# Will this change to a Trainium2 kernel pass its check?

The kernel runs 3 model parts in a row (pythia1b, helium, granmoe) on the 8 cores of one Trainium2 chip. It is written with Tile and Bass and kept as a source tree under src/, which a build step joins into one file. The check builds it, runs it in the instruction-level simulator with the race detector on, and compares the outputs with a reference. The source before the change passes.

## The change

~~~diff
--- a/src/common/rows.py
+++ b/src/common/rows.py
@@ -10,12 +10,17 @@
     there = evacuate.copy(k, nc.vector, bank, done, out, src)
     s.frees(done, *(own[j] for j in which))
     s.frees(there, rows)
-def send(k, dst, src, cols=slice(0, 256)):
-    k.x.send_home(dst[:, :, :, :], lambda r: [(dst[:, t, r, cols], src[:, t, 0, cols]) for t in range(2)])
+def send(k, dst, src):
+    k.x.send_home(dst[:, :, :, :], lambda r: [(dst[:, t, r, :], src[:, t, 0, :]) for t in range(2)])
 def send_tiles(k, rows):
     k.x.send_home(rows[:], lambda r: [(rows[:, t, j, r], rows[:, t, j, 0]) for t in range(2) for j in range(2)])
 def store(k, engines, stores):
     for _ in k.x.at_home(*engines):
         for queue, rows, out in stores:
-            queue.dma_start(out=out.rearrange("(t p) n -> p t n", p=Q), in_=rows)
+            if len(rows.shape) == 3 and len(out.shape) == 2:
+                out = out.rearrange("(t p) n -> p t n", p=Q)
+            queue.dma_start(out=out, in_=rows)
+def halves(queues, tensors, out):
+    tiles = out.rearrange("(t p) (r j f) -> t p r j f", p=Q, j=2, f=P)
+    return [(queues[t], rows[:, t], tiles[t, :, :, j]) for j, rows in enumerate(tensors) for t in range(2)]
 
--- a/src/granmoe/norm.py
+++ b/src/granmoe/norm.py
@@ -1,26 +1,12 @@
 from src.common import rms, setup
 from src.common.names import ACT, ALU
-from src.common.order import wait
 from src.granmoe.config import EPS, K, ROWS
-from src.helium.config import LAST
 def rows(k, s):
-    nc, p, he = k.nc, k.gr, k.he
+    nc, p = k.nc, k.gr
     nc.scalar.preload_act_table(ACT.Sqrt)
-    bank = k.banks.next(s)
-    wait(nc.tensor, bank.free)
-    out = bank.f[:, 0:K * ROWS]
-    for r in range(8):
-        nc.tensor.matmul(out, lhsT=k.use(k.ident)[:], rhs=he.last_recv[:, r, :, :], start=r == 0, stop=False, skip_group_check=True)
-    for j in range(2):
-        inst = nc.tensor.matmul(out.rearrange("p (r j t) -> p r j t", r=4, j=2)[:, :, j, :], lhsT=k.ident[:], rhs=k.py.y[j][:, 0:4, LAST], start=False, stop=j == 1, skip_group_check=True)
-    done = k.pe.up(inst)
-    wait(nc.vector, done)
-    bank.free = there = k.dve.up(nc.vector.tensor_copy(out=p.y1[:], in_=out))
-    wait(nc.scalar, there)
     squared = k.act.up(nc.scalar.activation(out=p.sq[:], in_=p.y1[:], func=ACT.Square))
     gain = setup.columns(k, "granmoe_g_a", K).unsqueeze(2).to_broadcast([128, K, ROWS])
-    h = k.dve.up(nc.vector.tensor_tensor(out=p.h[:], in0=p.y1[:], in1=gain, op=ALU.mult), after=there)
-    s.frees(done, he.last_recv, *k.py.y)
+    h = k.dve.up(nc.vector.tensor_tensor(out=p.h[:], in0=p.y1[:], in1=gain, op=ALU.mult))
     s.frees(h, p.y1, p.h)
     s.frees(squared, p.y1)
     return h, squared
--- a/src/granmoe/plan.py
+++ b/src/granmoe/plan.py
@@ -13,7 +13,7 @@
         self.keys = [a("hm", 3072 * j, f"g_keys{j}", [P, 24, 64], BF, (8, 9)) for j in range(3)]
         self.v = [a("att", 5376 + 3072 * j, f"g_v{j}", [P, 24, 64], BF, (5, 10)) for j in range(3)]
         self.kt = a("early", 0, "g_kt", [P, PAIRS, KEYS], BF, (9, 10))
-        self.y1 = a("early", 14336, "g_y1", [P, K, ROWS], BF, (10, 11))
+        self.y1 = a("small", 0, "g_y1", [P, K, ROWS], BF, (0, 11))
         self.sq = a("early", 14720, "g_sq", [P, K, ROWS], BF, (10, 10))
         self.h = a("early", 15104, "g_h", [P, K, ROWS], BF, (10, 10))
         self.root = a("early", 15488, "g_root", [P, ROWS], F32, (10, 10))
--- a/src/helium/down.py
+++ b/src/helium/down.py
@@ -1,17 +1,14 @@
-from src.common import evacuate, matmul
+from src.common import matmul
 from src.common.names import ALU, P
 from src.common.order import wait
-from src.helium.config import FF, LAST, ROWS
+from src.helium.config import FF, ROWS
 def tile(k, s, d):
     nc, p = k.nc, k.he
     bank = k.banks.next(s)
     pairs = [(p.w_down[f // 2][0:n, f % 2, d * P:(d + 1) * P], p.hid[f][0:n]) for f, n in enumerate(FF)]
-    done = ready = matmul.group(k, bank, bank.f[:, 0:ROWS], pairs)
-    if d < 8:
-        ready = evacuate.copy(k, nc.scalar, bank, done, p.last[:, d, :], bank.f[:, LAST])
-        s.frees(ready, p.last)
+    done = matmul.group(k, bank, bank.f[:, 0:ROWS], pairs)
     row, part = k.py.y[d % 2], p.part[d // 8]
-    wait(nc.vector, ready)
+    wait(nc.vector, done)
     bank.free = k.dve.up(nc.vector.scalar_tensor_tensor(out=part[:, d % 8, :], in0=row[:, d // 2, :], scalar=0.125, in1=bank.f[:, 0:ROWS], op0=ALU.mult, op1=ALU.add))
     s.frees(bank.free, part, row)
     return done
--- a/src/helium/plan.py
+++ b/src/helium/plan.py
@@ -18,8 +18,6 @@
         self.hid = [a("hid", 384 * f, f"h_hid{f}", [P, ROWS], BF, (8, 9)) for f in range(len(FF))]
         self.part = [a("part", 6144 + 3072 * j, f"h_part{j}", [P, 8, ROWS], BF, (9, 10)) for j in range(2)]
         self.recv = [a("late", 3072 * j, f"h_recv{j}", [P, 8, ROWS], BF, (9, 11)) for j in range(2)]
-        self.last = a("small", 11520, "last_part", [P, 8, 24], BF, (9, 10))
-        self.last_recv = a("small", 0, "last_recv", [P, 8, 8, 24], BF, (0, 10))
         self.own = [a("small", 7680 + 384 * j, f"h_own{j}", [P, ROWS], BF, (10, 11)) for j in range(2)]
         self.rows = a("mlp", 8192, "h_rows", [96, 2, 2, 8, P], BF, (10, 11))
 
--- a/src/pythia1b/plan.py
+++ b/src/pythia1b/plan.py
@@ -36,6 +36,6 @@
         self.y = [a("late", 6144 + 3072 * j, f"y{j}", [P, 8, HALF], BF, (0, 10)) for j in range(2)]
         self.own = [[a("small", 6144 + 768 * (1 - h) + 384 * j, f"own{h}{j}", [P, HALF], BF, (5, 11)) for j in range(2)] for h in range(2)]
         self.acc = a("small", 9472, "acc", [P, HALF], F32, (6, 6))
-        self.rows = [a("mlp", 16384, "rows0", [Q, 2, 8, 256], BF, (10, 11)), a("small", 8448, "rows1", [Q, 2, 1, 256], BF, (6, 11))]
+        self.rows = [[a("mlp", 16384 + 4096 * j, f"rows0{j}", [Q, 2, 8, P], BF, (10, 11)) for j in range(2)], a("small", 8448, "rows1", [Q, 2, 1, 256], BF, (6, 11))]
         self.late_rows = k.nc.dram_tensor("late_rows", [Q, 2, 8, 256], BF)
 
--- a/src/schedule.py
+++ b/src/schedule.py
@@ -7,6 +7,7 @@
 from src.granmoe import rotation, scores as granmoe_scores
 from src.granmoe.plan import Plan as GranmoePlan
 from src.helium import down as helium_down, fold as helium_fold, gate, load as helium_load, norm as helium_norm
+from src.helium.config import LAST
 from src.helium.plan import Plan as HeliumPlan
 from src.pythia1b import down, fold, load, mix, norm, project, scores, tables, up
 from src.pythia1b.config import EARLY, LATE
@@ -16,7 +17,7 @@
     k = Kernel(tc, ins, outs)
     setup.place(k)
     k.py, k.he, k.gr = PythiaPlan(k), HeliumPlan(k), GranmoePlan(k)
-    targets = [*k.py.recv[LATE], *k.py.recv[EARLY], *k.py.y, k.he.last_recv, *k.he.recv, k.gr.recv, k.he.rows, k.py.rows[EARLY]]
+    targets = [*k.py.recv[LATE], *k.py.recv[EARLY], *k.py.y, k.gr.y1, *k.he.recv, k.gr.recv, k.he.rows, *k.py.rows[EARLY]]
     with tc.manual_schedule():
         k.nc.gpsimd.memset(k.gr.recv[:], 0.0)
         k.x = Exchange(k, [t[:] for t in targets] + [k.py.late_rows[:, :, :, :]], 17)
@@ -104,7 +105,6 @@
     with Section(k) as s:
         down.tiles(k, s, EARLY, EVEN[5:6])
         helium_down.tiles(k, s, range(8))
-    k.x.send(k.he.last_recv[:], k.he.last[:], repeat="R p d t -> S p R d t")
     k.x.scatter_parts(k.he.recv[0][:], k.he.part[0][:])
     with Section(k) as s:
         helium_down.tiles(k, s, range(8, 16))
@@ -113,50 +113,49 @@
 def granmoe(k):
     p, he = k.py, k.he
     with Section(k) as s:
-        down.tiles(k, s, EARLY, EVEN[6:])
+        down.tiles(k, s, EARLY, EVEN[6:7])
+        helium_fold.tile(k, s, 0)
+        down.tiles(k, s, EARLY, EVEN[7:])
+    k.x.send(k.gr.y1[:], he.own[0][:, LAST], repeat="R p t -> S p R t")
+    k.x.scatter_parts(p.recv[EARLY][0][:], p.part[EARLY][0][:])
     out = k.outs[0]
     rows.store(k, [ENG.SP], [(k.nc.sync, p.rows[LATE][:, :, 0], out[192:384, 0:256]),
                             (k.nc.sync, p.late_rows[:, :, 1:8].rearrange("p t r f -> p t (r f)"), out[192:384, 256:])])
     with Section(k) as s:
+        down.tiles(k, s, EARLY, ODD[:4])
+        h, squared = granmoe_norm.rows(k, s)
+        root = granmoe_norm.root(k, s, squared)
+        there = granmoe_project.emit(k, s, h, root)
+        down.tiles(k, s, EARLY, ODD[4:5])
+        new, _ = granmoe_project.turn(k, s, there)
+        down.tiles(k, s, EARLY, ODD[5:])
         helium_fold.arrived(k, s)
-    k.x.scatter_parts(p.recv[EARLY][0][:], p.part[EARLY][0][:])
+    k.x.scatter_parts(p.recv[EARLY][1][:], p.part[EARLY][1][:])
     with Section(k) as s:
         keys.pairs(k, s, range(12))
-        down.tiles(k, s, EARLY, ODD[:5])
-        folded = [helium_fold.tile(k, s, j) for j in range(2)]
-        h, squared = granmoe_norm.rows(k, s)
-        down.tiles(k, s, EARLY, ODD[5:6])
-        root = granmoe_norm.root(k, s, squared)
-        there = granmoe_project.emit(k, s, h, root)
-        rows.turn(k, s, he.own, (0, 1), he.rows, he.rows[:, :, :, 0], *folded)
-        down.tiles(k, s, EARLY, ODD[6:7])
+        there = granmoe_scores.emit(k, s)
+        folded = helium_fold.tile(k, s, 1)
+        rows.turn(k, s, he.own, (0, 1), he.rows, he.rows[:, :, :, 0], folded)
     rows.send_tiles(k, he.rows)
     with Section(k) as s:
-        new, _ = granmoe_project.turn(k, s, there)
-        down.tiles(k, s, EARLY, ODD[7:8])
-    k.x.scatter_parts(p.recv[EARLY][1][:], p.part[EARLY][1][:])
-    with Section(k) as s:
-        there = granmoe_scores.emit(k, s)
         folded = fold.tile(k, s, EARLY, 0)
-        warm.fill(k, s, 10)
         there = granmoe_mix.turn(k, s, there)
-        rows.turn(k, s, p.own[EARLY], (0,), p.rows[EARLY], p.rows[EARLY][:, :, 0, 0:128], folded)
-    rows.send(k, p.rows[EARLY], p.rows[EARLY], slice(0, 128))
+        rows.turn(k, s, p.own[EARLY], (0,), p.rows[EARLY][0], p.rows[EARLY][0][:, :, 0], folded)
+    rows.send(k, p.rows[EARLY][0], p.rows[EARLY][0])
     with Section(k) as s:
         there = granmoe_mix.values(k, s, there, new)
-        warm.fill(k, s, 5)
+        folded = fold.tile(k, s, EARLY, 1)
         output.project(k, s, there)
     output.send(k)
+    with Section(k) as s:
+        rows.turn(k, s, p.own[EARLY], (1,), p.rows[EARLY][1], p.rows[EARLY][1][:, :, 0], folded)
+    rows.send(k, p.rows[EARLY][1], p.rows[EARLY][1])
 def ends(k):
     p = k.py
     with Section(k) as s:
-        folded = fold.tile(k, s, EARLY, 1)
-        rows.turn(k, s, p.own[EARLY], (1,), p.rows[EARLY], p.rows[EARLY][:, :, 0, 128:256], folded)
-    rows.send(k, p.rows[EARLY], p.rows[EARLY], slice(128, 256))
-    with Section(k) as s:
-        warm.fill(k, s, 16)
+        warm.fill(k, s, 24)
         output.finish(k, s)
     k.nc.scalar.dma_start(out=k.outs[2][:, :], in_=k.gr.rows[:])
     rows.store(k, [ENG.SP], [(k.nc.sync, k.he.rows[:].rearrange("p t j r f -> p t (j r f)"), k.outs[1][:, :]),
-                            (k.nc.sync, p.rows[EARLY][:].rearrange("p t r f -> p t (r f)"), k.outs[0][0:192, :])])
+                            *rows.halves([k.nc.sync] * 2, p.rows[EARLY], k.outs[0][0:192, :])])
 
~~~

## Review

The diff moves the Granmoe input g_y1 into the exchange targets, removes last_recv, and reorders granmoe() in src/schedule.py. Which order do the parts and their first sections have at the start of the unchanged schedule, and which names does it import?

~~~text
$ cat -n src/schedule.py | sed -n '1,80p'
1	from src.common import rows, setup, warm
2	from src.common.exchange import Exchange
3	from src.common.kernel import Kernel
4	from src.common.names import ACT, ENG
5	from src.common.order import Section, wait
6	from src.granmoe import keys, load as granmoe_load, mix as granmoe_mix, norm as granmoe_norm, output, project as granmoe_project
7	from src.granmoe import rotation, scores as granmoe_scores
8	from src.granmoe.plan import Plan as GranmoePlan
9	from src.helium import down as helium_down, fold as helium_fold, gate, load as helium_load, norm as helium_norm
10	from src.helium.plan import Plan as HeliumPlan
11	from src.pythia1b import down, fold, load, mix, norm, project, scores, tables, up
12	from src.pythia1b.config import EARLY, LATE
13	from src.pythia1b.plan import Plan as PythiaPlan
14	EVEN, ODD = range(0, 16, 2), range(1, 16, 2)
15	def run(tc, ins, outs):
16	    k = Kernel(tc, ins, outs)
17	    setup.place(k)
18	    k.py, k.he, k.gr = PythiaPlan(k), HeliumPlan(k), GranmoePlan(k)
19	    targets = [*k.py.recv[LATE], *k.py.recv[EARLY], *k.py.y, k.he.last_recv, *k.he.recv, k.gr.recv, k.he.rows, k.py.rows[EARLY]]
20	    with tc.manual_schedule():
21	        k.nc.gpsimd.memset(k.gr.recv[:], 0.0)
22	        k.x = Exchange(k, [t[:] for t in targets] + [k.py.late_rows[:, :, :, :]], 17)
23	        first_rows(k)
24	        attention_and_late_rows(k)
25	        late_exchange(k)
26	        helium(k)
27	        granmoe(k)
28	        ends(k)
29	        k.x.close()
30	    k.arena.close()
31	def first_rows(k):
32	    weights = load.weights(k)
33	    setup.early(k)
34	    with Section(k) as s:
35	        load.rows(k, s)
36	        k.nc.scalar.preload_act_table(ACT.Sqrt)
37	        k.stream.batch(s, k.small[0], k.vectors[0].loads(), k.nc.scalar)
38	        k.stream.batch(s, k.small[1], k.vectors[1].loads(), k.nc.sync)
39	        k.stream.run(s, weights[:8])
40	        k.stream.batch(s, k.small[5], load.angles(k) + granmoe_load.angles(k), k.nc.sync)
41	        k.stream.run(s, weights[8:])
42	        norm.emit(k, s)
43	    load.residual(k)
44	    project.emit(k)
45	    rotation.emit(k)
46	def attention_and_late_rows(k):
47	    p = k.py
48	    with Section(k) as s:
49	        k.stream.run(s, helium_load.gate_up(k, 0))
50	        scores.emit(k, s)
51	        up.tiles(k, s, LATE, (0, 1, 2))
52	        mix.turn(k, s, LATE)
53	        up.tiles(k, s, LATE, (3,))
54	        mix.values(k, s, LATE)
55	        up.tiles(k, s, LATE, (4,))
56	        mix.turn(k, s, EARLY)
57	        up.tiles(k, s, LATE, (5,))
58	        mix.values(k, s, EARLY)
59	        up.tiles(k, s, LATE, (6, 7))
60	        s.frees(k.mark["scores"], p.q, p.k)
61	    with Section(k) as s:
62	        tables.residual(k, s)
63	    for j, which in enumerate((EVEN, ODD)):
64	        with Section(k) as s:
65	            down.tiles(k, s, LATE, which)
66	        k.x.scatter_parts(p.recv[LATE][j][:], p.part[LATE][j][:])
67	def late_exchange(k):
68	    p = k.py
69	    with Section(k) as s:
70	        up.tiles(k, s, EARLY, (0,))
71	        wait(k.nc.vector, k.mark["hid", EARLY, 0])
72	        fold.tile_on_dve(k, s, LATE, 0)
73	        up.tiles(k, s, EARLY, (1, 2, 3, 4))
74	    k.x.gather_tiles(p.y[0][:], p.own[LATE][0][:])
75	    with Section(k) as s:
76	        fold.tile(k, s, LATE, 1)
77	    k.x.gather_tiles(p.y[1][:], p.own[LATE][1][:])
78	    with Section(k) as s:
79	        up.tiles(k, s, EARLY, (5, 6))
80	        wait(k.nc.sync, k.mark["hid", EARLY, 6])
~~~

Lines 15 to 30 show the Exchange taking its targets and the count 17, and line 21 a memset of k.gr.recv ahead of it. The order of granmoe() lies beyond line 80. Exchange from line 22 leads into its import path: how are order, semaphores, receiving calls and the count 17 handled there?

~~~text
$ cat -n src/common/exchange.py | sed -n '1,80p'
1	from concourse import bass
2	from concourse.replica_groups import get_cc_xor_peer_info
3	from src.common.names import CORES, ENG
4	ALL = [list(range(CORES))]
5	ARMS = 128
6	class Exchange:
7	    def __init__(self, k, targets, slots):
8	        self.k = k
9	        self.guard = k.tc.collective(replica_groups=ALL, shared_outs=targets, sems=slots)
10	        self.cc = self.guard.__enter__()
11	        self.slot = 0
12	    def close(self):
13	        self.guard.__exit__(None, None, None)
14	    def send(self, dst, src, **pattern):
15	        sem = self.cc.sems[self.slot]
16	        self.slot += 1
17	        inc = self.cc.remote_dma_broadcast_einops(dst, src, remote_sem=sem, **pattern)
18	        self.cc.wait_inc(sem, inc, acquire=[dst])
19	    def scatter_parts(self, dst, src):
20	        self.send(dst, src, rearrange="R p S t -> S p R t")
21	    def gather_tiles(self, dst, src):
22	        self.send(dst, src, repeat="R p t -> S p R t")
23	    def send_home(self, whole, pairs):
24	        sem = self.cc.sems[self.slot]
25	        self.slot += 1
26	        for arm in self.k.tc.SwitchCoreId([ENG.Pool], n=ARMS):
27	            rank = arm.logical % CORES
28	            if rank:
29	                peer = get_cc_xor_peer_info(arm.logical, rank)
30	                to = dict(rid=peer.peer_routing_id, pnc=peer.peer_pid, write_sem=sem.sem)
31	                pieces = [([bass.Src(src)], [bass.Dst(dst, **to)]) for dst, src in pairs(rank)]
32	                self.cc.remote_dma_fused([bass.RemoteDMATransfer(dma_engine_mask=peer.peer_dma_mask, pieces=pieces)])
33	            else:
34	                masks = (get_cc_xor_peer_info(arm.logical + r, r).peer_dma_mask for r in range(1, CORES))
35	                self.cc.wait_inc(sem, sum(mask.bit_count() for mask in masks), acquire=[whole])
36	    def at_home(self, *engines):
37	        for arm in self.k.tc.SwitchCoreId(engines, n=ARMS):
38	            if arm.logical % CORES == 0:
39	                yield
~~~

Lines 14 to 35 answer that each exchange takes the next semaphore slot; send issues its send and then a wait_inc that acquires the destination; send_home sends on Pool per rank, except rank 0, whose arm has the wait_inc instead. The constructor takes 17 as slots. Now back to the schedule hunks: in the unchanged order, which sections, sends and stores surround the moved folds and rows?

~~~text
$ cat -n src/schedule.py | sed -n '80,159p'
80	        wait(k.nc.sync, k.mark["hid", EARLY, 6])
81	        k.stream.run(s, helium_load.gate_up(k, 1))
82	        up.tiles(k, s, EARLY, (7,))
83	        rows.turn(k, s, p.own[LATE], (0, 1), p.rows[LATE], p.rows[LATE][:, :, 0])
84	    rows.send(k, p.late_rows, p.rows[LATE])
85	def helium(k):
86	    with Section(k) as s:
87	        k.nc.scalar.preload_act_table(ACT.Sqrt)
88	        gains = helium_norm.gains(k, s)
89	        down.tiles(k, s, EARLY, EVEN[:5], k.nc.scalar)
90	        total = helium_norm.squares(k, s)
91	        first = [gate.first_products(k, s, gains), *(gate.products(k, s, f) for f in (1, 2))]
92	        root = helium_norm.root(k, s, total)
93	        for f, made in enumerate(first):
94	            gate.finish(k, s, f, *made, root)
95	        gate.tiles(k, s, (3,), root)
96	    with Section(k) as s:
97	        gate.tiles(k, s, (4, 5, 6), root)
98	        keys.pad(k, s)
99	        k.stream.run(s, helium_load.down(k))
100	        k.stream.run(s, granmoe_load.output(k))
101	        k.stream.run(s, granmoe_load.cache(k, "k"))
102	        k.stream.run(s, granmoe_load.projections(k))
103	        k.stream.run(s, granmoe_load.cache(k, "v"))
104	    with Section(k) as s:
105	        down.tiles(k, s, EARLY, EVEN[5:6])
106	        helium_down.tiles(k, s, range(8))
107	    k.x.send(k.he.last_recv[:], k.he.last[:], repeat="R p d t -> S p R d t")
108	    k.x.scatter_parts(k.he.recv[0][:], k.he.part[0][:])
109	    with Section(k) as s:
110	        helium_down.tiles(k, s, range(8, 16))
111	        output.zeros(k, s)
112	    k.x.scatter_parts(k.he.recv[1][:], k.he.part[1][:])
113	def granmoe(k):
114	    p, he = k.py, k.he
115	    with Section(k) as s:
116	        down.tiles(k, s, EARLY, EVEN[6:])
117	    out = k.outs[0]
118	    rows.store(k, [ENG.SP], [(k.nc.sync, p.rows[LATE][:, :, 0], out[192:384, 0:256]),
119	                            (k.nc.sync, p.late_rows[:, :, 1:8].rearrange("p t r f -> p t (r f)"), out[192:384, 256:])])
120	    with Section(k) as s:
121	        helium_fold.arrived(k, s)
122	    k.x.scatter_parts(p.recv[EARLY][0][:], p.part[EARLY][0][:])
123	    with Section(k) as s:
124	        keys.pairs(k, s, range(12))
125	        down.tiles(k, s, EARLY, ODD[:5])
126	        folded = [helium_fold.tile(k, s, j) for j in range(2)]
127	        h, squared = granmoe_norm.rows(k, s)
128	        down.tiles(k, s, EARLY, ODD[5:6])
129	        root = granmoe_norm.root(k, s, squared)
130	        there = granmoe_project.emit(k, s, h, root)
131	        rows.turn(k, s, he.own, (0, 1), he.rows, he.rows[:, :, :, 0], *folded)
132	        down.tiles(k, s, EARLY, ODD[6:7])
133	    rows.send_tiles(k, he.rows)
134	    with Section(k) as s:
135	        new, _ = granmoe_project.turn(k, s, there)
136	        down.tiles(k, s, EARLY, ODD[7:8])
137	    k.x.scatter_parts(p.recv[EARLY][1][:], p.part[EARLY][1][:])
138	    with Section(k) as s:
139	        there = granmoe_scores.emit(k, s)
140	        folded = fold.tile(k, s, EARLY, 0)
141	        warm.fill(k, s, 10)
142	        there = granmoe_mix.turn(k, s, there)
143	        rows.turn(k, s, p.own[EARLY], (0,), p.rows[EARLY], p.rows[EARLY][:, :, 0, 0:128], folded)
144	    rows.send(k, p.rows[EARLY], p.rows[EARLY], slice(0, 128))
145	    with Section(k) as s:
146	        there = granmoe_mix.values(k, s, there, new)
147	        warm.fill(k, s, 5)
148	        output.project(k, s, there)
149	    output.send(k)
150	def ends(k):
151	    p = k.py
152	    with Section(k) as s:
153	        folded = fold.tile(k, s, EARLY, 1)
154	        rows.turn(k, s, p.own[EARLY], (1,), p.rows[EARLY], p.rows[EARLY][:, :, 0, 128:256], folded)
155	    rows.send(k, p.rows[EARLY], p.rows[EARLY], slice(128, 256))
156	    with Section(k) as s:
157	        warm.fill(k, s, 16)
158	        output.finish(k, s)
159	    k.nc.scalar.dma_start(out=k.outs[2][:, :], in_=k.gr.rows[:])
~~~

From the diff: plan.py of Granmoe moves g_y1 to offset 0 of the region named small with lifetime 0 to 11, where last_recv lay before. Which tiles are placed in the regions small, mlp and late over src/, at which offsets and lifetimes, and which of them meet g_y1 or the two new rows0 tiles?

~~~text
$ grep -rnE '"(small|mlp|late)"|def place|arena\.|a = k\.' src
src/schedule.py:30:    k.arena.close()
src/common/arena.py:5:    "late": 12288,
src/common/arena.py:6:    "small": 12288,
src/common/arena.py:7:    "mlp": 73728,
src/common/arena.py:28:    def place(self, region, at, name, shape, dtype, phases):
src/common/setup.py:5:def place(k):
src/common/setup.py:6:    place = k.arena.place
src/common/vectors.py:8:        place = k.arena.place
src/pythia1b/plan.py:5:        a = k.arena.place
src/pythia1b/plan.py:13:        self.w_o = a("mlp", 0, "w_o", [P, 2, 2048], BF, (0, 10))
src/pythia1b/plan.py:14:        self.w_up = [a("mlp", 8192 * (1 + i), f"w_up{i}", [P, 4, 1024], BF, (0, 6)) for i in range(4)]
src/pythia1b/plan.py:15:        self.w_down = [a("mlp", 8192 * (5 + i), f"w_down{i}", [P, 2, 2048], BF, (0, 10)) for i in range(4)]
src/pythia1b/plan.py:34:        self.recv = [None, [a("late", 3072 * j, f"recv1{j}", [P, 8, HALF], BF, (0, 6)) for j in range(2)]]
src/pythia1b/plan.py:35:        self.recv[0] = [a(*at, f"recv0{j}", [P, 8, HALF], BF, life) for j, (at, life) in enumerate(((("att", 2304), (7, 11)), (("mlp", 24576), (10, 11))))]
src/pythia1b/plan.py:36:        self.y = [a("late", 6144 + 3072 * j, f"y{j}", [P, 8, HALF], BF, (0, 10)) for j in range(2)]
src/pythia1b/plan.py:37:        self.own = [[a("small", 6144 + 768 * (1 - h) + 384 * j, f"own{h}{j}", [P, HALF], BF, (5, 11)) for j in range(2)] for h in range(2)]
src/pythia1b/plan.py:38:        self.acc = a("small", 9472, "acc", [P, HALF], F32, (6, 6))
src/pythia1b/plan.py:39:        self.rows = [a("mlp", 16384, "rows0", [Q, 2, 8, 256], BF, (10, 11)), a("small", 8448, "rows1", [Q, 2, 1, 256], BF, (6, 11))]
src/pythia1b/rotary.py:10:    a = k.dve.up(nc.vector.tensor_tensor(out=p.turn[:, 0, :], in0=t[0:TURNED, 0, :], in1=p.cos[:], op=ALU.mult))
src/granmoe/plan.py:5:        a = k.arena.place
src/granmoe/plan.py:12:        self.w_o = a("mlp", 36864, "g_w_o", [P, 2, 1024], BF, (8, 10))
src/granmoe/plan.py:29:        self.recv = a("small", 3072, "g_recv", [P, 8, 192], BF, (0, 11))
src/build.py:181:    def place(name):
src/helium/plan.py:5:        a = k.arena.place
src/helium/plan.py:8:        self.w_down = [a("mlp", 8192 * (1 + i), f"h_w_down{i}", [P, 2, 2048], BF, (8, 9)) for i in range(3)]
src/helium/plan.py:9:        self.w_down.append(a("mlp", 32768, "h_w_down3", [P, 1, 2048], BF, (8, 9)))
src/helium/plan.py:14:        self.acc = a("small", 9472, "h_acc", [P, 2, ROWS], F32, (8, 8))
src/helium/plan.py:15:        self.sums = a("small", 11008, "h_sums", [P, ROWS], BF, (8, 8))
src/helium/plan.py:16:        self.seen = a("small", 9472, "h_seen", [1, 16], BF, (10, 10))
src/helium/plan.py:20:        self.recv = [a("late", 3072 * j, f"h_recv{j}", [P, 8, ROWS], BF, (9, 11)) for j in range(2)]
src/helium/plan.py:21:        self.last = a("small", 11520, "last_part", [P, 8, 24], BF, (9, 10))
src/helium/plan.py:22:        self.last_recv = a("small", 0, "last_recv", [P, 8, 8, 24], BF, (0, 10))
src/helium/plan.py:23:        self.own = [a("small", 7680 + 384 * j, f"h_own{j}", [P, ROWS], BF, (10, 11)) for j in range(2)]
src/helium/plan.py:24:        self.rows = a("mlp", 8192, "h_rows", [96, 2, 2, 8, P], BF, (10, 11))
~~~

The region small holds h_own at 7680 and g_recv at 3072, rows0 keeps 16384 in mlp, and in the old order keys.pairs led the section ahead of granmoe_norm, while the new one puts it after granmoe_project.turn. The hazards are banks or key tiles crossing that order, and the mlp reuse. What do emit and turn in the module granmoe_project, moved by the diff, read, write and free?

~~~text
$ cat -n src/granmoe/project.py | sed -n '1,60p'
1	from src.common import matmul
2	from src.common.names import ALU
3	from src.common.order import wait
4	from src.granmoe.config import K, ROWS
5	def emit(k, s, h, root):
6	    nc, p = k.nc, k.gr
7	    bank = k.banks.next(s)
8	    for i, w in enumerate((p.w_q, p.w_kv)):
9	        done = matmul.group(k, bank, bank.f[:, ROWS * i:ROWS * (i + 1)], [(w[:, c, :], p.h[:, c, :]) for c in range(K)], h)
10	    wait(nc.vector, done, root)
11	    factors = p.root[:].unsqueeze(1).to_broadcast([128, 2, ROWS])
12	    bank.free = k.dve.up(nc.vector.tensor_tensor(out=p.qkv[:], in0=bank.f[:, 0:2 * ROWS].rearrange("p (i b) -> p i b", i=2), in1=factors, op=ALU.mult))
13	    s.frees(done, p.h, p.w_q, p.w_kv)
14	    s.frees(bank.free, p.root, p.qkv)
15	    return bank.free
16	def turn(k, s, there):
17	    nc, p = k.nc, k.gr
18	    bank = k.banks.next(s)
19	    wait(nc.tensor, bank.free, there)
20	    for g in range(2):
21	        nc.tensor.matmul(bank.f[:, ROWS * g:ROWS * (g + 1)], lhsT=p.rot[:, g, :], rhs=p.qkv[:, 0, :], start=True, stop=True)
22	    done = k.pe.up(nc.tensor.matmul(bank.f[:, 2 * ROWS:3 * ROWS], lhsT=p.rot[0:64, 2, :], rhs=p.qkv[0:64, 1, :], start=True, stop=True))
23	    vbank = k.banks.next(s)
24	    wait(nc.tensor, vbank.free)
25	    vdone = k.pe.up(nc.tensor.transpose(vbank.b[0:ROWS, 0:64], p.qkv[64:128, 1, :], k.use(k.ident)[64:128, 64:128]))
26	    wait(nc.scalar, vdone)
27	    vbank.free = k.act.up(nc.scalar.copy(out=p.vn[:], in_=vbank.b[0:ROWS, 0:64]))
28	    wait(nc.sync, vbank.free)
29	    new = k.stream.load(s, p.v[2], p.v[2][64:65, :, :], p.vn[:])
30	    copies = ((nc.vector, nc.vector.tensor_copy, k.dve), (nc.scalar, nc.scalar.copy, k.act))
31	    marks = []
32	    for d, (engine, copy, count) in enumerate(copies):
33	        r = slice(64 * d, 64 * d + 64)
34	        wait(engine, done, k.mark["qb0"])
35	        src = bank.f[r, 0:2 * ROWS].rearrange("p (g b d) -> p b g d", g=2, d=2)[:, :, :, d]
36	        count.up(copy(out=p.qb[r].rearrange("p (b c) -> p b c", c=52)[:, :, 2 * d:2 * d + 2], in_=src))
37	        src = bank.f[r, 2 * ROWS:3 * ROWS].rearrange("p (b d) -> p b d", d=2)[:, :, d]
38	        marks.append(count.up(copy(out=p.kt[r, :, 320], in_=src)))
39	        s.frees(marks[-1], p.qb, p.kt)
40	    bank.free = marks[1]
41	    s.frees(done, p.rot, p.qkv)
42	    s.frees(vdone, p.qkv)
43	    s.frees(vbank.free, p.vn)
44	    s.frees(new, p.vn)
45	    return new, marks
~~~

Project.py lines 31 to 40 answer: turn copies one bank on the vector and scalar engines, writes p.kt at column 320 on both, waits on k.mark["qb0"], yet sets bank.free to marks[1], the scalar one only. The diff now runs keys.pairs after that. How does pairs in src/granmoe/keys.py use banks and p.kt?

~~~text
$ cat -n src/granmoe/keys.py | sed -n '1,40p'
1	from src.common import evacuate
2	from src.common.names import P
3	from src.common.order import wait
4	from src.granmoe.config import TILES
5	def pair(k, s, i):
6	    nc, p = k.nc, k.gr
7	    bank = k.banks.next(s)
8	    wait(nc.tensor, bank.free)
9	    for j, n in TILES:
10	        src = p.keys[j][:, 2 * i:2 * i + 2, :].rearrange("p b e -> p (b e)")
11	        inst = nc.tensor.matmul(bank.f[:, P * j:P * j + n], lhsT=src, rhs=k.use(k.ident)[:, 0:n], start=True, stop=True)
12	    done = k.pe.up(inst)
13	    there = evacuate.copy(k, nc.scalar if i % 2 else nc.vector, bank, done, p.kt[:, i, 0:320], bank.f[:, 0:320])
14	    s.frees(done, *p.keys)
15	    s.frees(there, p.kt)
16	def pad(k, s):
17	    t = k.gr.keys[2]
18	    s.frees(k.pool.up(k.nc.gpsimd.memset(t[64:128], 0.0)), t)
19	def pairs(k, s, which):
20	    for i in which:
21	        pair(k, s, i)
~~~

Line 18 of src/granmoe/project.py takes its bank from k.banks.next and line 19 waits on bank.free of that bank, line 24 on that of the second bank, vbank. Which rotation over how many banks does the name banks hold, and does next itself add any wait that would order the vector copy of line 36 or 38 before the bank's next writer?

~~~text
$ cat -n src/common/banks.py | sed -n '1,40p'
1	from src.common.names import BF, F32, P
2	class Bank:
3	    def __init__(self, nc, i):
4	        self.tensor = nc.alloc_psum_tensor(f"bank{i}", [P, 512], F32)
5	        self.f = self.tensor[:]
6	        self.b = self.tensor[:].bitcast(BF)
7	        self.free = None
8	class Banks:
9	    def __init__(self, nc):
10	        self.ring = [Bank(nc, i) for i in range(8)]
11	        self.turn = 0
12	    def next(self, section):
13	        bank = self.ring[self.turn % 8]
14	        self.turn += 1
15	        section.banks[bank.tensor.name] = bank
16	        return bank
~~~

Project.py line 3 imports wait from src/common/order.py and schedule.py line 5 takes Section from there. How does wait treat a mark, what do Section and frees record, and does a later wait on one engine's mark carry earlier marks of another engine along?

~~~text
$ cat -n src/common/order.py | sed -n '1,75p'
1	class Count:
2	    def __init__(self, tc, name):
3	        self.name, self.sem = name, tc.alloc_semaphore(name)
4	        self.n = 0
5	        self.entry = 0
6	        self.seen = {}
7	    def up(self, inst, after=None, by=1):
8	        if after is not None and after[1] > after[0].entry:
9	            inst.wait_op(after[0].sem, after[1] - after[0].entry, "sem-ge")
10	        inst.then_inc(self.sem, by)
11	        self.n += by
12	        return self, self.n
13	def wait(engine, *marks):
14	    for mark in marks:
15	        if mark is None:
16	            continue
17	        count, value = mark
18	        if value > count.entry and value > count.seen.get(engine, 0):
19	            engine.wait_ge(count.sem, value - count.entry)
20	            count.seen[engine] = value
21	class Section:
22	    def __init__(self, k):
23	        self.k, self.done, self.last, self.constants = k, {}, {}, {}
24	    def __enter__(self):
25	        for count in self.k.counts:
26	            count.entry = count.n
27	            count.seen = {}
28	        self.guard = self.k.tc.tile_critical(done=self.done)
29	        self.guard.__enter__()
30	        self.banks = {}
31	        self.k.section = self
32	        return self
33	    def frees(self, mark, *tensors):
34	        count, value = mark
35	        assert value > count.entry, "a mark from before this section"
36	        for t in tensors:
37	            before = self.last.get((t.name, count.name))
38	            self.last[t.name, count.name] = (count, max(value, before[1] if before else 0), t)
39	    def __exit__(self, *exc):
40	        if exc[0] is None:
41	            for bank in self.banks.values():
42	                if bank.free is not None and bank.free[1] > bank.free[0].entry:
43	                    self.frees(bank.free, bank.tensor)
44	            for count, value, t in self.last.values():
45	                self.done.setdefault((count.sem, value - count.entry), []).append(t[:])
46	            for count in self.k.counts:
47	                if count.n > count.entry:
48	                    self.done.setdefault((count.sem, count.n - count.entry), [])
49	            if self.done:
50	                self.done[next(iter(self.done))].extend(t[:] for t in self.constants.values())
51	            self.k.section = None
52	        return self.guard.__exit__(*exc)
~~~

Order.py lines 18 and 35 answer: wait drops a mark from before the section, frees asserts on it, and wait notes only the count of its own mark as seen (line 20). Keys.pair frees p.kt and keys itself; banks.next rotates eight banks without a wait. Which lines name own, recv and part with frees, and where is qb0 set?

~~~text
$ grep -rnE '\bown\[|\.own\b|qb0|p\.seen|\.recv\[|LAST =|def arrived|part\[|def tile' src
src/main.py:14:def tile_stack_pythia1b_helium_granmoe_kernel(tc, ins, outs):
src/schedule.py:19:    targets = [*k.py.recv[LATE], *k.py.recv[EARLY], *k.py.y, k.he.last_recv, *k.he.recv, k.gr.recv, k.he.rows, k.py.rows[EARLY]]
src/schedule.py:21:        k.nc.gpsimd.memset(k.gr.recv[:], 0.0)
src/schedule.py:66:        k.x.scatter_parts(p.recv[LATE][j][:], p.part[LATE][j][:])
src/schedule.py:74:    k.x.gather_tiles(p.y[0][:], p.own[LATE][0][:])
src/schedule.py:77:    k.x.gather_tiles(p.y[1][:], p.own[LATE][1][:])
src/schedule.py:83:        rows.turn(k, s, p.own[LATE], (0, 1), p.rows[LATE], p.rows[LATE][:, :, 0])
src/schedule.py:108:    k.x.scatter_parts(k.he.recv[0][:], k.he.part[0][:])
src/schedule.py:112:    k.x.scatter_parts(k.he.recv[1][:], k.he.part[1][:])
src/schedule.py:122:    k.x.scatter_parts(p.recv[EARLY][0][:], p.part[EARLY][0][:])
src/schedule.py:131:        rows.turn(k, s, he.own, (0, 1), he.rows, he.rows[:, :, :, 0], *folded)
src/schedule.py:137:    k.x.scatter_parts(p.recv[EARLY][1][:], p.part[EARLY][1][:])
src/schedule.py:143:        rows.turn(k, s, p.own[EARLY], (0,), p.rows[EARLY], p.rows[EARLY][:, :, 0, 0:128], folded)
src/schedule.py:154:        rows.turn(k, s, p.own[EARLY], (1,), p.rows[EARLY], p.rows[EARLY][:, :, 0, 128:256], folded)
src/common/rows.py:7:    pairs = [(bank.b[0:Q, P * (n * t + i):P * (n * t + i + 1)], own[j][:, Q * t:Q * (t + 1)]) for t in range(2) for i, j in enumerate(which)]
src/common/rows.py:11:    s.frees(done, *(own[j] for j in which))
src/pythia1b/down.py:4:def tile(k, s, half, d, engine):
src/pythia1b/down.py:11:    there = evacuate.copy(k, engine or (nc.scalar if d // 2 % 2 else nc.vector), bank, done, p.part[half][d % 2][:, d // 2, :], bank.f[:, 0:HALF])
src/pythia1b/down.py:12:    s.frees(there, p.part[half][d % 2])
src/pythia1b/down.py:15:def tiles(k, s, half, which, engine=None):
src/pythia1b/plan.py:35:        self.recv[0] = [a(*at, f"recv0{j}", [P, 8, HALF], BF, life) for j, (at, life) in enumerate(((("att", 2304), (7, 11)), (("mlp", 24576), (10, 11))))]
src/pythia1b/plan.py:37:        self.own = [[a("small", 6144 + 768 * (1 - h) + 384 * j, f"own{h}{j}", [P, HALF], BF, (5, 11)) for j in range(2)] for h in range(2)]
src/pythia1b/fold.py:4:def tile_on_dve(k, s, half, j):
src/pythia1b/fold.py:6:    recv, out = p.recv[half][j], p.own[half][j]
src/pythia1b/fold.py:11:def tile(k, s, half, j):
src/pythia1b/fold.py:14:    recv, out = p.recv[half][j], p.own[half][j]
src/pythia1b/up.py:5:def tile(k, s, half, f):
src/pythia1b/up.py:15:def tiles(k, s, half, which):
src/pythia1b/scores.py:5:def tile(k, s, i):
src/granmoe/output.py:7:    k.mark["qb0"] = k.dve.up(nc.vector.memset(p.qb[:], 0.0))
src/granmoe/output.py:9:    s.frees(k.mark["qb0"], p.qb)
src/granmoe/output.py:16:    sent = evacuate.copy(k, nc.vector, bank, done, p.recv[:, 0], bank.f[:, 0:K * ROWS])
src/granmoe/output.py:25:    done = fold.parts(k, bank, bank.f[:, 0:K * ROWS], [p.recv[:, r, :] for r in range(8)])
src/granmoe/project.py:34:        wait(engine, done, k.mark["qb0"])
src/granmoe/load.py:3:def tiles(ap):
src/build.py:67:        self.own = bound(n for n in self.tree.body if n not in self.drop)
src/build.py:71:        if name in self.own:
src/build.py:93:            if not local(n.id) and (n.id in self.own or n.id in self.names):
src/build.py:110:        if isinstance(n, (ast.FunctionDef, ast.AsyncFunctionDef, ast.ClassDef)) and not local(n.name) and n.name in self.own:
src/helium/down.py:5:def tile(k, s, d):
(54 lines in all)
~~~

The grep shows qb0 set in src/granmoe/output.py line 7 and the two sides of pythia parts freed per engine; it cut off before LAST and the helium fold lines, which stay unshown. The diff splits granmoe_scores.emit from granmoe_mix.turn, which takes its mark. What does emit in scores.py return, and which tiles are freed there?

~~~text
$ cat -n src/granmoe/scores.py | sed -n '1,60p'
1	from src.common import matmul, softmax
2	from src.granmoe.config import KEYS, PAIRS
3	def emit(k, s, *marks):
4	    p = k.gr
5	    bank = k.banks.next(s)
6	    out = bank.f[0:48, 0:KEYS]
7	    done = matmul.group(k, bank, out, [(p.qb[:, 48 * i:48 * i + 48], p.kt[:, i, :]) for i in range(PAIRS)], *marks)
8	    there = softmax.rows(k, bank, done, out, p.p[:], p.soft)
9	    s.frees(done, p.qb, p.kt)
10	    s.frees(there, p.p, p.soft)
11	    return there
~~~

The same hunk hands the mark of scores.emit to mix.turn one section later, and order.py line 35 refuses a frees on a mark from before the section. Does src/granmoe/mix.py use there only through wait, or also in a frees or in another tensor's bank?

~~~text
$ cat -n src/granmoe/mix.py | sed -n '1,60p'
1	from src.common import evacuate, transpose
2	from src.common.names import P
3	from src.common.order import wait
4	from src.granmoe.config import PAIRS
5	TILES = [(0, 128), (1, 128), (2, 65)]
6	def turn(k, s, there):
7	    nc, p = k.nc, k.gr
8	    bank = k.banks.next(s)
9	    pairs = [(bank.b[0:n, 48 * j:48 * j + 48], p.p[:, P * j:P * j + n]) for j, n in TILES]
10	    done = transpose.into(k, bank, pairs, 48, there)
11	    evacuate.copy(k, nc.vector, bank, done, p.pt[:, 0:2, :], bank.b[:, 0:96])
12	    there = evacuate.copy(k, nc.vector, bank, done, p.pt[0:65, 2, :], bank.b[0:65, 96:144])
13	    s.frees(done, p.p)
14	    s.frees(there, p.pt)
15	    return there
16	def values(k, s, there, new):
17	    nc, p = k.nc, k.gr
18	    bank = k.banks.next(s)
19	    wait(nc.tensor, bank.free, there, new)
20	    for i in range(PAIRS):
21	        for j, n in TILES:
22	            v = p.v[j][0:n, 2 * i:2 * i + 2, :].rearrange("p b e -> p (b e)")
23	            inst = nc.tensor.matmul(bank.f[:, 4 * i:4 * i + 4], lhsT=v, rhs=p.pt[0:n, j, 4 * i:4 * i + 4], start=j == 0, stop=j == 2)
24	    done = k.pe.up(inst)
25	    wait(nc.vector, done, k.mark["mix0"])
26	    for d in range(2):
27	        r = slice(64 * d, 64 * d + 64)
28	        src = bank.f[r, 0:48].rearrange("p (i d g) -> p g i d", d=2, g=2)[:, :, :, d]
29	        there = k.dve.up(nc.vector.tensor_copy(out=p.mix[r].rearrange("p g (i d) -> p g i d", d=2)[:, :, :, d], in_=src))
30	    bank.free = there
31	    s.frees(done, p.pt, *p.v)
32	    s.frees(there, p.mix)
33	    return there
~~~

The diff calls helium_fold.tile for tile 0 two sections earlier than before, sends the LAST columns of own[0] after that section, and moves helium_fold.arrived behind the y1 read; the import on line 9 of schedule.py points to src/helium/fold.py. What do tile and arrived read, wait for and free there?

~~~text
$ cat -n src/helium/fold.py | sed -n '1,50p'
1	from src.common import evacuate, fold
2	from src.helium.config import ROWS
3	def arrived(k, s):
4	    p = k.he
5	    s.frees(k.pool.up(k.nc.gpsimd.tensor_copy(out=p.seen[:], in_=p.recv[1][0:1, 0, 0:16])), p.seen, p.recv[1])
6	def tile(k, s, j):
7	    p = k.he
8	    bank = k.banks.next(s)
9	    done = fold.parts(k, bank, bank.f[:, 0:ROWS], [p.recv[j][:, r, :] for r in range(8)])
10	    there = evacuate.copy(k, k.nc.vector, bank, done, p.own[j][:], bank.f[:, 0:ROWS])
11	    s.frees(done, p.recv[j])
12	    s.frees(there, p.own[j])
13	    return there
~~~

Scores.py line 7 reads p.kt on marks given by the caller, and the diff passes none; mix.py uses there as a mark into transpose.into and frees none of it; fold.py shows arrived and tile freeing recv and own. The norm entry waits, LAST and the library are still open. Does the check report a race on g_kt between the key copies and the score matmuls?

## Verdict

1. The change puts keys.pairs(range(12)) and granmoe_scores.emit(k, s) into one Section. Before, schedule.py lines 124 and 139 had them in different Sections, and frees (keys.py line 15, project.py line 39) published p.kt to the later one.
2. Now scores.py line 7 reads p.kt[:, i, :] for each pair with empty marks. The waits that order.py itself writes inside a Section come from wait (lines 13 to 20) and up (lines 8 and 9), and frees acts at exit (lines 39 to 52).
3. The p.kt copies run on vector and scalar in turn (keys.py line 13). Tensor waits only on bank.free: with eight banks (banks.py line 10), pair 11 reuses pair 3's bank, and the scores bank, the thirteenth taken, is pair 4's. So even with a likely bank wait in matmul.group, the copies of pairs 5 to 11 stay unordered with the matmuls. This hazard likely fires.
4. Column 320 is written by turn one Section earlier and freed on both engines (project.py lines 38 and 39): likely ordered at entry, library unread.
5. Turn's bank carries only the scalar mark (line 40); the vector copy against pair 3 stays open, as the entry waits were not read.
6. mix.turn takes an older mark; its frees use new marks (mix.py lines 13 and 14): no refusal from those frees.
7. g_y1 at small 0 and the split rows0 look sound; LAST, the y1 send and the Pool order stay open.
8. Step 3 weighs most: a data race on g_kt.

Forecast: data race.

## The check

~~~text
tile_stack_pythia1b_helium_granmoe.py: 49 modules, 1369 lines
E   concourse.bass_interp.WorkerRaceCondition: Worker process crashed during simulation: 1 (exit code 1), 2 (exit code 1), 3 (exit code 1), 4 (exit code 1), 5 (exit code 1), 6 (exit code 1), 7 (exit code 1), 8 (exit code 1)
E   Worker 1 raised bass_rust.PsumBankConflict: PSUM bank conflict (core 0): PE WRITE(bank5) and the earlier DVE READ(bank5) both use PSUM bank 5, partitions 0-31, and nothing orders them: the earlier instruction is DVE instruction #186 and engine PE is only synchronized with DVE instructions through #184. Two engines may not access one 2048-byte PSUM bank within the same 32-partition quadrant at the same time, reads included and whether or not their bytes overlap (here partitions 0-63 on DVE and 0-127 on PE): the bank is one single-ported RAM per partition and the hardware does not arbitrate. On trn2 the NEFF runs to completion and NRT reports TRAINIUM_NC_ERROR_TYPE_PSUM_COLLISION (NRT_EXEC_COMPLETED_WITH_ERR, code 1004), a colliding read can return corrupted data and a colliding Activation or DVE write is mostly dropped; measured for every pairing of a PE write, an Activation read or write and a DVE read or write in one block, clean across quadrants and across banks. Order the two with a semaphore wait, or put them on different banks. (neuron-cc's scheduler fences such pairs, in a 
E   Prior Instruction I-2495 : DVE TensorCopy out=[dt.bfloat16@timed_kernel/g_kt_224_set+320:[[3852, 64], [321, 12]]] in=[dt.float32@bank5_set+48:[[512, 64], [2, 12]]]  update:S[dve]++1 layer=timed_kernel
E   Current Instruction I-2572 :  PE Matmult wait:S[act]>=72 out=[dt.float32@bank5_set:[[512, 128], [1, 128]]] in=[dt.bfloat16@timed_kernel/ident_94_set:[[128, 128], [1, 128]], dt.bfloat16@timed_kernel/g_keys0_218_set+384:[[1536, 128], [1, 128]]] start_tensor_calc=True stop_tensor_calc=True tile_size=(128, 128) tile_position=(0, 0)  layer=timed_kernel
E   Prior READ AP: PhysicalAccessPattern(ap=[[512, 64], [2, 12]], offset=48, dtype=dt.float32, dynamic_ap_info=None, memref='bank5', memsetref='bank5_set', shape_register=None, bass_ap=None)
E   Current WRITE AP: PhysicalAccessPattern(ap=[[512, 128], [1, 128]], offset=0, dtype=dt.float32, dynamic_ap_info=None, memref='bank5', memsetref='bank5_set', shape_register=None, bass_ap=None)
E   Prior Instruction Traceback:
E     File "test_sim_stack_pythia1b_helium_granmoe.py", line 1161, in test_tile_stack_pythia1b_helium_granmoe
E       _rtest()
E     File "test_sim_stack_pythia1b_helium_granmoe.py", line 867, in test_tile_stack_pythia1b_helium_granmoe
E       _ret = tile_stack_pythia1b_helium_granmoe_kernel(tc, ins, outs)
E     File "src/main.py:15, in tile_stack_pythia1b_helium_granmoe_kernel
E       schedule__run(tc, ins, outs)
E     File "src/schedule.py:28, in schedule__run
E       schedule__granmoe(k)
E     File "src/schedule.py:130, in schedule__granmoe
E       new, _ = granmoe_project__turn(k, s, there)
E     File "src/granmoe/project.py:38, in granmoe_project__turn
E       marks.append(count.up(copy(out=p.kt[r, :, 320], in_=src)))
E   Current Instruction Traceback:
E     File "test_sim_stack_pythia1b_helium_granmoe.py", line 1161, in test_tile_stack_pythia1b_helium_granmoe
E       _rtest()
E     File "test_sim_stack_pythia1b_helium_granmoe.py", line 867, in test_tile_stack_pythia1b_helium_granmoe
E       _ret = tile_stack_pythia1b_helium_granmoe_kernel(tc, ins, outs)
E     File "src/main.py:15, in tile_stack_pythia1b_helium_granmoe_kernel
E       schedule__run(tc, ins, outs)
E     File "src/schedule.py:28, in schedule__run
E       schedule__granmoe(k)
E     File "src/schedule.py:135, in schedule__granmoe
E       granmoe_keys__pairs(k, s, range(12))
E     File "src/granmoe/keys.py:21, in granmoe_keys__pairs
E       granmoe_keys__pair(k, s, i)
E     File "src/granmoe/keys.py:11, in granmoe_keys__pair
E       inst = nc.tensor.matmul(bank.f[:, common_names__P * j:common_names__P * j + n], lhsT=src, rhs=k.use(k.ident)[:, 0:n], start=True, stop=True)
E   (The other workers' errors are in this exception's `raised`, and on stderr.)
1 failed
~~~

## Finding the cause

The verdict came out as data race, but on bank5: PE is not ordered after the vector copy of project.py line 38, and the g_kt read of the score matmuls was not what fired. Does lib/concourse/tile.py define tile_critical and its done argument?

~~~text
$ grep -rnE 'def tile_critical|TileCritical|critical.*done|done=' lib/concourse/tile.py
(nothing)
~~~

The message shows PE waiting on S[act] 72 alone at its matmul in keys.py line 11, which matches bank.free = marks[1]. Scores.py line 7 calls matmul.group with marks; does src/common/matmul.py wait on each mark and on bank.free before the first matmul?

~~~text
$ cat -n src/common/matmul.py | sed -n '1,40p'
1	from src.common.order import wait
2	def group(k, bank, out, pairs, *marks):
3	    nc = k.nc
4	    wait(nc.tensor, bank.free, *marks)
5	    last = len(pairs) - 1
6	    for i, (left, right) in enumerate(pairs):
7	        inst = nc.tensor.matmul(out, lhsT=left, rhs=right, start=i == 0, stop=i == last)
8	    return k.pe.up(inst)
~~~

The copies in keys.py line 13 go through evacuate.copy, imported in keys.py line 1. Which mark does src/common/evacuate.py return for the two engines, and does it set bank.free to that same mark?

~~~text
$ cat -n src/common/evacuate.py | sed -n '1,30p'
1	from src.common.names import ACT, ALU
2	from src.common.order import wait
3	def copy(k, engine, bank, ready, out, in_):
4	    wait(engine, ready)
5	    if engine is k.nc.scalar:
6	        bank.free = k.act.up(engine.copy(out=out, in_=in_))
7	    else:
8	        bank.free = k.dve.up(engine.tensor_copy(out=out, in_=in_))
9	    return bank.free
10	def add_column(k, engine, bank, ready, out, in_, column):
11	    wait(engine, ready)
12	    if engine is k.nc.scalar:
13	        bank.free = k.act.up(engine.activation(out=out, in_=in_, func=ACT.Identity, bias=column, scale=1.0))
14	    else:
15	        bank.free = k.dve.up(engine.tensor_scalar_add(out, in_, column))
16	    return bank.free
17	def add_tensor(k, bank, ready, out, in_, other, column=None):
18	    nc = k.nc
19	    wait(nc.vector, ready)
20	    if column is None:
21	        inst = nc.vector.tensor_tensor(out=out, in0=in_, in1=other, op=ALU.add)
22	    else:
23	        inst = nc.vector.scalar_tensor_tensor(out=out, in0=in_, scalar=column, in1=other, op0=ALU.add, op1=ALU.add)
24	    bank.free = k.dve.up(inst)
25	    return bank.free
26	def add_then_scale(k, bank, ready, out, in_, column, factor):
27	    wait(k.nc.vector, ready)
28	    bank.free = k.dve.up(k.nc.vector.tensor_scalar(out=out, in0=in_, scalar1=column, scalar2=factor, op0=ALU.add, op1=ALU.mult))
29	    return bank.free
~~~

The first grep found nothing in lib/concourse/tile.py, so where tile_critical is defined was not shown; matmul.group waits on bank.free and each mark, and evacuate.copy returns bank.free. Which file of lib/concourse defines tile_critical?

~~~text
$ grep -rnE tile_critical lib/concourse
(library or docs, not printed)
~~~

Section of order.py passes its done table to tile_critical, so the documentation may state what an entry orders for a tile that more than one semaphore releases. Which pages of docs/ name tile_critical?

~~~text
$ grep -rnE tile_critical docs
(library or docs, not printed)
~~~

The definition lies in lib/concourse/tile_rust.pyi line 849, and docs/trainium-docs/programming-models/02-tile.md line 118 says Tile puts no waits between the instructions of a section body; done is treated below that line. For a tile listed under several marks in done, must every one of them be reached?

~~~text
$ cat -n docs/trainium-docs/programming-models/02-tile.md | sed -n '114,172p'
(library or docs, not printed)
~~~

The bank and kt marks of turn are in question: which lines over src/ set bank.free or pick a mark from marks?

~~~text
$ grep -rnE 'bank\.free =|bank\.free, |marks\[|free = marks' src
src/common/evacuate.py:6:        bank.free = k.act.up(engine.copy(out=out, in_=in_))
src/common/evacuate.py:8:        bank.free = k.dve.up(engine.tensor_copy(out=out, in_=in_))
src/common/evacuate.py:13:        bank.free = k.act.up(engine.activation(out=out, in_=in_, func=ACT.Identity, bias=column, scale=1.0))
src/common/evacuate.py:15:        bank.free = k.dve.up(engine.tensor_scalar_add(out, in_, column))
src/common/evacuate.py:24:    bank.free = k.dve.up(inst)
src/common/evacuate.py:28:    bank.free = k.dve.up(k.nc.vector.tensor_scalar(out=out, in0=in_, scalar1=column, scalar2=factor, op0=ALU.add, op1=ALU.mult))
src/common/transpose.py:4:    wait(nc.tensor, bank.free, *marks)
src/common/warm.py:9:    bank.free = k.pe.up(inst)
src/common/order.py:43:                    self.frees(bank.free, bank.tensor)
src/common/rms.py:12:    bank.free = k.act.up(nc.scalar.activation(out=out, in_=sums, func=ACT.Sqrt, bias=eps, scale=1.0 / features))
src/common/matmul.py:4:    wait(nc.tensor, bank.free, *marks)
src/common/softmax.py:12:    bank.free = k.act.up(nc.scalar.activation(out=out, in_=scores, func=ACT.Exp, bias=stat[:, 0:1], scale=scale, accum_out=stat[:, 1:2]))
src/pythia1b/norm.py:31:    s.frees(bank.free, p.xt)
src/pythia1b/norm.py:57:            turn(k, s, i, h, marks[h], readers[h])
src/pythia1b/project.py:17:        wait(nc.tensor, marks and marks[c])
src/pythia1b/up.py:11:    bank.free = k.act.up(nc.scalar.activation(out=p.hid[half][f][:], in_=bank.f[:, 0:HALF], func=ACT.Gelu_apprx_tanh, bias=k.col("pythia1b_b_up", f), scale=1.0))
src/pythia1b/up.py:13:    s.frees(bank.free, p.hid[half][f])
src/pythia1b/rotary.py:12:    bank.free = k.dve.up(nc.vector.tensor_tensor(out=p.turn[:, 1, :], in0=bank.f[0:TURNED, 0:ROWS], in1=p.sin[:], op=ALU.mult))
src/granmoe/mix.py:19:    wait(nc.tensor, bank.free, there, new)
src/granmoe/mix.py:30:    bank.free = there
src/granmoe/norm.py:16:    summed = rms.add_squares(k, bank.f[:, 0:ROWS], [p.sq[:, c, :] for c in range(K)], True, True, bank.free, squared)
src/granmoe/output.py:28:    bank.free = there = k.dve.up(nc.vector.scalar_tensor_tensor(out=p.y2[:], in0=summed, scalar=RESIDUAL, in1=p.y1[:], op0=ALU.mult, op1=ALU.add))
src/granmoe/project.py:12:    bank.free = k.dve.up(nc.vector.tensor_tensor(out=p.qkv[:], in0=bank.f[:, 0:2 * ROWS].rearrange("p (i b) -> p i b", i=2), in1=factors, op=ALU.mult))
src/granmoe/project.py:14:    s.frees(bank.free, p.root, p.qkv)
src/granmoe/project.py:19:    wait(nc.tensor, bank.free, there)
src/granmoe/project.py:27:    vbank.free = k.act.up(nc.scalar.copy(out=p.vn[:], in_=vbank.b[0:ROWS, 0:64]))
src/granmoe/project.py:39:        s.frees(marks[-1], p.qb, p.kt)
src/granmoe/project.py:40:    bank.free = marks[1]
src/granmoe/project.py:43:    s.frees(vbank.free, p.vn)
src/helium/down.py:12:    bank.free = k.dve.up(nc.vector.scalar_tensor_tensor(out=part[:, d % 8, :], in0=row[:, d // 2, :], scalar=0.125, in1=bank.f[:, 0:ROWS], op0=ALU.mult, op1=ALU.add))
src/helium/down.py:13:    s.frees(bank.free, part, row)
src/helium/norm.py:10:        s.frees(marks[-1], k.py.y[j])
src/helium/norm.py:31:    done = rms.add_squares(k, bank.f[:, 0:ROWS], [p.sums[:]], True, True, bank.free, total)
~~~

02-tile.md lines 118 and 147 to 153 say that a section body gets no waits from Tile between its own instructions, that with done= a tile listed under several keys counts as finished once all of them are reached, and that code behind the section which depends on how the body used a listed tile is held until that tile's value. The grep shows no line of src/ that frees turn's bank on the vector mark. Does the check pass with that mark listed for bank5, and with the key copies awaited by the scores?

The message names bank5: the vector copy of project.py line 38 reads it, and the PE matmul of keys.py line 11 writes it while waiting on S[act] alone. In turn both vector and scalar read that bank, but line 40 keeps marks[1], the scalar mark, in bank.free, and order.py lines 41 to 43 list no other for it. The change moves keys.pairs behind turn, one Section later, and the ring comes round to bank5 with PE synchronized with DVE through #184 while the copy is #186. The same hunk joins keys.pairs with granmoe_scores.emit(k, s) in one Section without marks: PE would read p.kt while the later copies of keys.py line 13 are unordered. The patch lists the vector mark for the bank and hands the last two key marks on.

~~~diff
--- a/src/granmoe/keys.py
+++ b/src/granmoe/keys.py
@@ -13,10 +13,10 @@
     there = evacuate.copy(k, nc.scalar if i % 2 else nc.vector, bank, done, p.kt[:, i, 0:320], bank.f[:, 0:320])
     s.frees(done, *p.keys)
     s.frees(there, p.kt)
+    return there
 def pad(k, s):
     t = k.gr.keys[2]
     s.frees(k.pool.up(k.nc.gpsimd.memset(t[64:128], 0.0)), t)
 def pairs(k, s, which):
-    for i in which:
-        pair(k, s, i)
+    return [pair(k, s, i) for i in which]
 
--- a/src/granmoe/project.py
+++ b/src/granmoe/project.py
@@ -36,7 +36,7 @@
         count.up(copy(out=p.qb[r].rearrange("p (b c) -> p b c", c=52)[:, :, 2 * d:2 * d + 2], in_=src))
         src = bank.f[r, 2 * ROWS:3 * ROWS].rearrange("p (b d) -> p b d", d=2)[:, :, d]
         marks.append(count.up(copy(out=p.kt[r, :, 320], in_=src)))
-        s.frees(marks[-1], p.qb, p.kt)
+        s.frees(marks[-1], p.qb, p.kt, bank.tensor)
     bank.free = marks[1]
     s.frees(done, p.rot, p.qkv)
     s.frees(vdone, p.qkv)
--- a/src/schedule.py
+++ b/src/schedule.py
@@ -132,8 +132,8 @@
         helium_fold.arrived(k, s)
     k.x.scatter_parts(p.recv[EARLY][1][:], p.part[EARLY][1][:])
     with Section(k) as s:
-        keys.pairs(k, s, range(12))
-        there = granmoe_scores.emit(k, s)
+        made = keys.pairs(k, s, range(12))
+        there = granmoe_scores.emit(k, s, *made[-2:])
         folded = helium_fold.tile(k, s, 1)
         rows.turn(k, s, he.own, (0, 1), he.rows, he.rows[:, :, :, 0], folded)
     rows.send_tiles(k, he.rows)
~~~

The check likely passes: PE waits for both readers of bank5 before the key matmuls, and the score matmuls wait for the last vector and scalar key copies. The open risk is another lost order around the early y1 send or the split rows.

~~~text
tile_stack_pythia1b_helium_granmoe.py: 49 modules, 1369 lines
Relative error of output 0 in the simulator: 4.121e-03
Relative error of output 1 in the simulator: 4.930e-03
Relative error of output 2 in the simulator: 5.028e-03
1 passed
~~~

The fix was run again with one part left out at a time (lines of the changed kernel):
- src/granmoe/keys.py:16: needed; without it: E   concourse.bass_interp.WorkerRaceCondition: Worker process crashed during simulation: 1 (exit code 1), 2 (exit code 1), 3 (exit code 1), 4 (exit code 1), 5 (exit code 1), 6 (exit code 1), 7 (exit c
- src/granmoe/keys.py:20: needed; without it: E   TypeError: 'NoneType' object is not subscriptable
- src/granmoe/project.py:39: needed; without it: E   concourse.bass_interp.WorkerRaceCondition: Worker process crashed during simulation: 1 (exit code 1), 2 (exit code 1), 3 (exit code 1), 5 (exit code 1), 6 (exit code 1), 7 (exit code 1), 8 (exit c
- src/schedule.py:135: needed; without it: E   concourse.bass_interp.WorkerRaceCondition: Worker process crashed during simulation: 1 (exit code 1), 2 (exit code 1), 3 (exit code 1), 4 (exit code 1), 5 (exit code 1), 6 (exit code 1), 7 (exit c

## Why

The change fails because keys.pairs now follows granmoe_project.turn. In turn, vector and scalar both read one PSUM bank, but project.py line 40 keeps the scalar mark alone in bank.free. The check reported a PE matmul of keys.py line 11 writing bank5, unordered with the vector copy of project.py line 38. Keys.pairs also shares a Section with granmoe_scores.emit, which got no marks for g_kt. The patch passed; leaving out project.py line 39 or schedule.py line 135 each brought back WorkerRaceCondition, but those cut-off messages name no tile.

Releasing turn's bank on the scalar mark alone passed in the old section order and failed in the new one, where listing the vector mark too, with key marks passed to the scores, held.

Read before the verdict: src/schedule.py:1-80, src/common/exchange.py:1-80, src/schedule.py:80-159, src/granmoe/project.py:1-60, src/granmoe/keys.py:1-40, src/common/banks.py:1-40, src/common/order.py:1-75, src/granmoe/scores.py:1-60, src/granmoe/mix.py:1-60, src/helium/fold.py:1-50.
